# Will this change to a Trainium2 kernel pass its check?

The kernel runs 3 model parts in a row (aimv2, helium, llama1b) on the 8 cores of one Trainium2 chip. It is written with Tile and Bass and kept as a source tree under src/, which a build step joins into one file. The check builds it, runs it in the instruction-level simulator with the race detector on, and compares the outputs with a reference. The source before the change passes.

## The change

~~~diff
--- a/src/common/ring.py
+++ b/src/common/ring.py
@@ -1,16 +1,22 @@
 class Ring:
     def __init__(self, A, banks):
-        self.A, self.banks, self.at, self.credit = A, banks, 0, {}
+        self.A, self.banks, self.at, self.credit, self.kept = A, banks, 0, {}, set()
     def open(self):
         self.credit = {}
     def take(self, engine):
+        while self.banks[self.at % len(self.banks)] in self.kept:
+            self.at += 1
         bank = self.banks[self.at % len(self.banks)]
         self.at += 1
         if bank in self.credit:
             lane, n = self.credit.pop(bank)
             lane.hold(engine, n)
         return bank
+    def keep(self, bank):
+        self.kept.add(bank)
+        return bank
     def free(self, bank, lane):
+        self.kept.discard(bank)
         self.credit[bank] = (lane, lane.n)
         lane.last(self.A.banks[bank])
 
--- a/src/llama1b/project.py
+++ b/src/llama1b/project.py
@@ -16,10 +16,11 @@
     ss = A.f32(other)[0:16, 0:1]
     n = L.pe.up(nc.tensor.matmul(ss, A["l_s16"][:, :], A["l_ones"][:, :], start=True, stop=True))
     L.pe.hold(nc.scalar, n)
-    n = norms.root(nc, A, L, ss, A["l_rs"][:, :], 2048, config.EPS)
+    norms.root(nc, A, L, ss, A["l_rs"][:, :], 2048, config.EPS)
     R.free(other, L.act)
-    bank = R.take(nc.tensor)
-    q = L.pe.up(pe.group(nc, A.f32(bank)[0:16, 0:384], ((A["l_h"][:, j, :], A["l_w"][:, j, :]) for j in range(16))))
+    bank = R.keep(R.take(nc.tensor))
+    L.pe.up(pe.group(nc, A.f32(bank)[0:16, 0:384], ((A["l_h"][:, j, :], A["l_w"][:, j, :]) for j in range(16))))
     L.ends(A, pe="l_h l_w l_s16 l_ones", act="l_rs eps")
-    return bank, q, n
+    L.pe.last(A.banks[bank])
+    return bank
 
--- a/src/llama1b/rope.py
+++ b/src/llama1b/rope.py
@@ -1,9 +1,7 @@
 from concourse import mybir
 from src.common import consts, evac
 ALU = mybir.AluOpType
-def turn(nc, A, L, R, bank, q, rs):
-    L.pe.hold(nc.vector, q)
-    L.act.hold(nc.vector, rs)
+def turn(nc, A, L, R, bank):
     psum, a, b = A.f32(bank)[0:16, :], A["l_a"], A["l_b"]
     x = psum[:, 0:320].rearrange("p (h c e) -> p h c e", h=5, c=2)
     def table(name, c):
--- a/src/llama1b/scores.py
+++ b/src/llama1b/scores.py
@@ -5,7 +5,7 @@
 ACT = mybir.ActivationFunctionType
 X = mybir.AxisListType.X
 def run(nc, A, L, R):
-    new, old = R.take(nc.tensor), R.take(nc.tensor)
+    new, old = R.keep(R.take(nc.tensor)), R.keep(R.take(nc.tensor))
     q = [A["l_Q"][:, a * 64:a * 64 + 64] for a in range(8)]
     pe.group(nc, A.f32(new)[0:64, 0:1], ((q[a], A["l_kn"][:, a:a + 1]) for a in range(8)))
     L.pe.up(pe.group(nc, A.f32(old)[0:64, :], ((q[a], A["l_KT"][:, a, :]) for a in range(8))))
--- a/src/llama1b/stages.py
+++ b/src/llama1b/stages.py
@@ -25,7 +25,10 @@
         projections.gain(nc, A, L)
 def project(K):
     with K.section("llama1b_project") as (nc, A, L, W, R):
-        rope.turn(nc, A, L, R, *projections.run(nc, A, L, R))
+        K.held = projections.run(nc, A, L, R)
+def turn(K):
+    with K.section("llama1b_rope") as (nc, A, L, W, R):
+        rope.turn(nc, A, L, R, K.held)
 def place(K):
     with K.section("llama1b_place") as (nc, A, L, W, R):
         rope.place(nc, A, L, R, 0)
--- a/src/schedule.py
+++ b/src/schedule.py
@@ -33,30 +33,29 @@
         helium.send(K, 0)
         aimv2.result(K, 0)
         aimv2.result(K, 1)
-        K.warm(8)
+        llama.keys(K, range(8))
+        K.warm(4)
         helium.project(K, 1)
         llama.merge(K)
         llama.gain(K)
-        llama.keys(K, range(0, 4))
         helium.turn(K, 1)
         llama.project(K)
-        llama.keys(K, range(4, 8))
-        K.warm(2)
-        llama.place(K)
         for i in (1, 2):
             helium.scores(K, i)
-        llama.scores(K)
         helium.divide(K, 1)
         helium.turn_weights(K, 1)
+        helium.divide(K, 2)
+        helium.mix(K, 1)
+        helium.turn_weights(K, 2)
+        helium.mix(K, 2)
+        llama.turn(K)
+        llama.place(K)
+        llama.scores(K)
         llama.exponents(K)
-        helium.divide(K, 2)
         llama.pairs(K, "V", (0,))
         llama.divide(K)
-        helium.mix(K, 1)
-        helium.turn_weights(K, 2)
         llama.turn_weights(K)
         llama.pairs(K, "V", (1,))
-        helium.mix(K, 2)
         llama.mix(K)
         helium.output(K, 0)
         store(K, outs[0][:, :].rearrange("(i p) n -> p i n", p=128), K.A["a_y0A"][:, :, :])
~~~

## Review

The diff adds a kept set to Ring.take, splits llama.project into project and turn, and moves helium sections between them. From the first hunk of the diff, src/common/ring.py: how do credit, open, take and free work together?

~~~text
$ cat -n src/common/ring.py | sed -n '1,60p'
1	class Ring:
2	    def __init__(self, A, banks):
3	        self.A, self.banks, self.at, self.credit = A, banks, 0, {}
4	    def open(self):
5	        self.credit = {}
6	    def take(self, engine):
7	        bank = self.banks[self.at % len(self.banks)]
8	        self.at += 1
9	        if bank in self.credit:
10	            lane, n = self.credit.pop(bank)
11	            lane.hold(engine, n)
12	        return bank
13	    def free(self, bank, lane):
14	        self.credit[bank] = (lane, lane.n)
15	        lane.last(self.A.banks[bank])
~~~

Ring.take cycles through banks and holds the engine only when credit has the bank; open empties credit; lines 1-15 do not show the callers. From those names: which lines of src/ construct, open, take and free the ring?

~~~text
$ grep -rnE 'Ring\(|\.open\(|\.take\(|R\.free\(|ring\.|\.banks' src
src/aimv2/norm.py:22:        bank = R.take(nc.tensor)
src/aimv2/norm.py:34:        R.free(bank, L.dve)
src/aimv2/output.py:8:    bank = R.take(nc.tensor)
src/aimv2/output.py:14:    R.free(bank, L.act)
src/aimv2/output.py:18:    bank, ks = R.take(nc.tensor), slice(4 * g, 4 * g + 4)
src/aimv2/output.py:27:    R.free(bank, L.dve)
src/aimv2/output.py:36:    bank, width = R.take(nc.tensor), out.shape[1]
src/aimv2/output.py:41:    R.free(bank, L.act)
src/aimv2/mlp.py:10:        bank = R.take(nc.tensor)
src/aimv2/mlp.py:16:    R.free(banks[0][0], L.act)
src/aimv2/mlp.py:20:    R.free(banks[1][0], L.dve)
src/aimv2/mlp.py:26:        bank = R.take(nc.tensor)
src/aimv2/mlp.py:37:            R.free(bank, L.dve)
src/aimv2/mlp.py:41:            R.free(bank, L.act)
src/aimv2/close.py:7:    bank, ks, part = R.take(nc.tensor), slice(4 * p, 4 * p + 4), A[f"a_rp{h}{p}"]
src/aimv2/close.py:13:    R.free(bank, L.dve)
src/aimv2/close.py:27:        bank = R.take(nc.tensor)
src/aimv2/close.py:35:        R.free(bank, L.dve if c else L.act)
src/aimv2/front.py:14:    first = qkv.banks(nc, R)
src/aimv2/front.py:23:    second = qkv.banks(nc, R)
src/aimv2/front.py:37:            mix[i // 2] = R.take(nc.tensor)
src/aimv2/attend.py:6:    bank = R.take(nc.tensor)
src/aimv2/attend.py:10:    L.dve.last(A.banks[bank])
src/aimv2/attend.py:11:    R.free(bank, L.act)
src/aimv2/attend.py:17:    bank = R.take(nc.tensor)
src/aimv2/attend.py:24:    R.free(bank, lane)
src/aimv2/attend.py:37:    R.free(bank, L.dve)
src/aimv2/qkv.py:5:    return {name: R.take(nc.tensor) for name in "kqv"}
src/aimv2/qkv.py:24:    R.free(held[name], lane)
src/common/kit.py:13:        self.W, self.R = stream.Stream(self.nc, self.A, self.L), ring.Ring(self.A, range(7))
src/common/kit.py:27:            self.W.open()
src/common/kit.py:28:            self.R.open()
src/common/arena.py:12:        self.banks = [nc.alloc_psum_tensor(f"bank{i}", (128, 512), F32) for i in range(8)]
src/common/arena.py:33:        return self.banks[b][:, :]
src/common/arena.py:35:        return self.banks[b][:, :].bitcast(BF)
src/common/ring.py:3:        self.A, self.banks, self.at, self.credit = A, banks, 0, {}
src/common/ring.py:7:        bank = self.banks[self.at % len(self.banks)]
src/common/ring.py:15:        lane.last(self.A.banks[bank])
src/common/pe.py:17:    L.pe.last(zeros, A.banks[SPARE])
src/llama1b/stages.py:34:        K.held = scoring.run(nc, A, L, R)
(85 lines in all)
~~~

The ring has banks 0 to 6 (kit.py line 13) and kit.py line 28 opens it; the listing was cut at 40 of 85 lines, so llama and helium frees are not yet shown. From line 28: when does a section clear the credit, and what orders one section after another?

~~~text
$ cat -n src/common/kit.py | sed -n '1,60p'
1	from contextlib import contextmanager
2	from concourse.mybir import EngineType as E
3	from src.common import arena, consts, exchange, lanes, pe, ring, stream
4	RECEIVED = ("a_mixS", "a_hmT0", "a_hmT1", "a_rp00", "a_rp01", "a_rp10", "a_rp11", "a_uT0", "a_uT1", "a_y0A", "h_x20", "h_x21", "h_scoutA", "h_x3A",
5	            "h_mixA0", "h_mixA1", "h_mixA2", "h_y1A0", "h_y1A1", "h_y1A2", "l_rp")
6	class Kit:
7	    def __init__(self, tc, ins, tables):
8	        self.tc, self.nc, self.ins = tc, tc.nc, ins
9	        self.A = arena.Arena(self.nc)
10	        self.A.plan(*tables)
11	        self.table = self.nc.inline_tensor(consts.table(), "consts")
12	        self.L = lanes.Lanes(tc, 12)
13	        self.W, self.R = stream.Stream(self.nc, self.A, self.L), ring.Ring(self.A, range(7))
14	        self.X, self.pid, self.held = None, None, None
15	    @contextmanager
16	    def exchanges(self):
17	        ordered = {E.PE, E.DVE, E.Pool, E.SP}
18	        self.nc.gpsimd.memset(self.A["l_rp"][:, :], 0.0)
19	        with self.tc.manual_schedule(engines=ordered), exchange.opened(self.tc, [self.A[n][:] for n in RECEIVED], 48) as self.X:
20	            yield
21	    def warm(self, count):
22	        with self.section("warm") as (nc, A, L, W, R):
23	            pe.warm(nc, A, L, count)
24	    @contextmanager
25	    def section(self, name):
26	        with self.L.section(name):
27	            self.W.open()
28	            self.R.open()
29	            self.A.ready.clear()
30	            yield self.nc, self.A, self.L, self.W, self.R
~~~

The ring listing of src/ ended before most llama1b and helium lines. From the same names in the diff: in which order do the llama1b files take and free banks?

~~~text
$ grep -rnE 'R\.take\(|R\.free\(|K\.held|held|^def ' src/llama1b
src/llama1b/stages.py:7:def constants(K):
src/llama1b/stages.py:10:def pairs(K, which, halves=(0, 1)):
src/llama1b/stages.py:14:def keys(K, which):
src/llama1b/stages.py:18:def merge(K):
src/llama1b/stages.py:23:def gain(K):
src/llama1b/stages.py:26:def project(K):
src/llama1b/stages.py:29:def place(K):
src/llama1b/stages.py:32:def scores(K):
src/llama1b/stages.py:34:        K.held = scoring.run(nc, A, L, R)
src/llama1b/stages.py:35:def exponents(K):
src/llama1b/stages.py:37:        scoring.exponents(nc, A, L, R, *K.held)
src/llama1b/stages.py:38:def divide(K):
src/llama1b/stages.py:41:def turn_weights(K):
src/llama1b/stages.py:44:def mix(K):
src/llama1b/stages.py:47:def output(K):
src/llama1b/stages.py:51:def total(K):
src/llama1b/mix.py:2:def turn(nc, A, L, R):
src/llama1b/mix.py:3:    bank = R.take(nc.tensor)
src/llama1b/mix.py:9:    R.free(bank, L.act)
src/llama1b/mix.py:11:def run(nc, A, L, R):
src/llama1b/mix.py:12:    bank = R.take(nc.tensor)
src/llama1b/mix.py:27:    R.free(bank, L.dve)
src/llama1b/mix.py:28:    R.free(bank, L.act)
src/llama1b/output.py:2:def parts(nc, A, L, R, at):
src/llama1b/output.py:5:        bank, cols, on = R.take(nc.tensor), slice(n * 512, (n + 1) * 512), "dve" if n % 2 else "act"
src/llama1b/output.py:10:        R.free(bank, L.dve if n % 2 else L.act)
src/llama1b/output.py:14:def residual(nc, A, L, R):
src/llama1b/output.py:17:        bank = R.take(nc.tensor)
src/llama1b/output.py:27:def total(nc, A, L, R, banks):
src/llama1b/output.py:34:        R.free(bank, L.dve if n % 2 else L.act)
src/llama1b/project.py:7:def gain(nc, A, L):
src/llama1b/project.py:14:def run(nc, A, L, R):
src/llama1b/project.py:15:    other = R.take(nc.tensor)
src/llama1b/project.py:20:    R.free(other, L.act)
src/llama1b/project.py:21:    bank = R.take(nc.tensor)
src/llama1b/rope.py:4:def turn(nc, A, L, R, bank, q, rs):
src/llama1b/rope.py:17:    R.free(bank, L.dve)
src/llama1b/rope.py:22:def place(nc, A, L, R, at):
src/llama1b/rope.py:25:    bank = R.take(nc.tensor)
src/llama1b/rope.py:30:    other = R.take(nc.tensor)
(60 lines in all)
~~~

Each section runs Lanes.section and then clears the ring credit (kit.py lines 26-29); the llama1b listing shows K.held written by scores at stages.py line 34. The change also writes K.held in project and reads it in turn. Does any helium line write K.held in between?

~~~text
$ grep -rnE 'held|^def |R\.take\(|R\.free\(|\bheld\b|range\(7\)' src/helium
src/helium/stages.py:4:def project(K, p):
src/helium/stages.py:9:def turn(K, p):
src/helium/stages.py:14:def scores(K, i):
src/helium/stages.py:18:def divide(K, i):
src/helium/stages.py:22:def turn_weights(K, i):
src/helium/stages.py:26:def mix(K, i):
src/helium/stages.py:34:def send(K, i):
src/helium/stages.py:36:def scout(K):
src/helium/stages.py:40:def output(K, i):
src/helium/angles.py:2:def twice(nc, A, L, W):
src/helium/angles.py:6:def turn(nc, A, L, R):
src/helium/angles.py:8:        bank = R.take(nc.tensor)
src/helium/angles.py:14:        R.free(bank, L.act)
src/helium/output.py:4:def scout(nc, A, L, R):
src/helium/output.py:5:    bank = R.take(nc.tensor)
src/helium/output.py:13:    R.free(bank, L.dve)
src/helium/output.py:16:def block(nc, A, L, R, i):
src/helium/output.py:17:    bank, x2 = R.take(nc.tensor), A["h_x21" if i else "h_x20"]
src/helium/output.py:22:    R.free(bank, L.dve)
src/helium/rope.py:4:def turn(nc, A, L, R, part, at):
src/helium/rope.py:14:        bank = R.take(nc.tensor)
src/helium/rope.py:23:        R.free(bank, L.dve)
src/helium/fold.py:5:def gains(nc, A, L, W):
src/helium/fold.py:10:def chunks(nc, A, L, W, name, ks):
src/helium/loads.py:1:def small(nc, A, W, ins):
src/helium/loads.py:5:def raw(nc, A, W, ins, name):
src/helium/loads.py:12:def keys(name):
src/helium/loads.py:14:def output(nc, A, W, ins):
src/helium/attend.py:6:def scores(nc, A, L, R, i, at):
src/helium/attend.py:10:        bank = R.take(nc.tensor)
src/helium/attend.py:16:def exponents(nc, A, L, R, i, banks):
src/helium/attend.py:26:        R.free(bank, L.act)
src/helium/attend.py:27:def divide(nc, A, L, i):
src/helium/attend.py:34:def turn(nc, A, L, R, i, at):
src/helium/attend.py:38:        blocks, bank = range(a, min(a + 4, m)), R.take(nc.tensor)
src/helium/attend.py:44:        R.free(bank, L.dve if a else L.act)
src/helium/attend.py:46:def mix(nc, A, L, R, i, at, scout):
src/helium/attend.py:49:    bank = R.take(nc.tensor)
src/helium/attend.py:58:    R.free(bank, lane)
src/helium/qkv.py:3:def pair(nc, A, L, R, part, first, on):
(45 lines in all)
~~~

Lanes.section in kit.py line 26 is what each section runs in. From that name and from the last, hold, up and ends calls in the diff: how do lanes record the last reader or writer?

~~~text
$ cat -n src/common/lanes.py | sed -n '1,75p'
1	from contextlib import contextmanager
2	class Lane:
3	    def __init__(self, home, name):
4	        self.home, self.sem, self.n, self.seen = home, home.tc.alloc_semaphore(name), 0, {}
5	    def up(self, ins, by=1):
6	        ins.then_inc(self.sem, by)
7	        self.n += by
8	        return self.n
9	    def hold(self, engine, n):
10	        if n > self.seen.get(engine.engine, 0):
11	            engine.wait_ge(self.sem, n)
12	            self.seen[engine.engine] = n
13	    def last(self, *tensors):
14	        self.home.done.setdefault((self.sem, self.n), []).extend(t[:] for t in tensors)
15	class Lanes:
16	    def __init__(self, tc, loads):
17	        self.tc, self.done = tc, None
18	        self.pe, self.act, self.dve, self.pool = (Lane(self, n) for n in ("pe", "act", "dve", "pool"))
19	        self.loads = [Lane(self, f"load{i}") for i in range(loads)]
20	    def ends(self, A, **names):
21	        for lane, text in names.items():
22	            if text:
23	                getattr(self, lane).last(*(A[name] for name in text.split()))
24	    @contextmanager
25	    def section(self, name):
26	        lanes = [self.pe, self.act, self.dve, self.pool, *self.loads]
27	        for lane in lanes:
28	            lane.n, lane.seen = 0, {}
29	        self.done = {}
30	        with self.tc.tile_critical(name=name, done=self.done):
31	            yield
32	            for lane in lanes:
33	                if lane.n:
34	                    self.done.setdefault((lane.sem, lane.n), [])
35	        self.done = None
~~~

No helium line names held, so those files do not overwrite K.held. Lanes.section resets counts and hands a done table of (semaphore, count) to tile_critical. From the helium listing, attend.py line 10 takes banks in a loop and line 26 frees later: how many banks does one section hold at a time, against six left by one kept bank?

~~~text
$ cat -n src/helium/attend.py | sed -n '1,62p'
1	from concourse import mybir
2	from src.common import consts, evac, pe
3	ALU = mybir.AluOpType
4	ACT = mybir.ActivationFunctionType
5	X = mybir.AxisListType.X
6	def scores(nc, A, L, R, i, at):
7	    L.dve.hold(nc.tensor, at)
8	    n, tok, out = (i + 1) * 128, slice(i * 128, (i + 1) * 128), []
9	    for h in range(2):
10	        bank = R.take(nc.tensor)
11	        s = A.f32(bank)
12	        nc.tensor.matmul(s[:, 0:n], A["h_qr"][:, 1 + h, tok], A["h_qr"][:, 0, 0:n], start=True, stop=False)
13	        last = nc.tensor.matmul(s[:, tok], consts.get(A, "ident"), consts.get(A, "mask"), start=False, stop=True)
14	        out.append((bank, L.pe.up(last)))
15	    return out
16	def exponents(nc, A, L, R, i, banks):
17	    n, st = (i + 1) * 128, A[f"h_stat{i}"]
18	    for h, (bank, at) in enumerate(banks):
19	        s = A.f32(bank)[:, 0:n]
20	        L.pe.hold(nc.vector, at)
21	        m = L.dve.up(nc.vector.tensor_reduce(out=st[:, 0, h:h + 1], in_=s, axis=X, op=ALU.max, negate=True))
22	        L.dve.last(A.banks[bank])
23	        L.dve.hold(nc.scalar, m)
24	        L.act.up(nc.scalar.activation(out=A[f"h_p{i}"][:, h, :], in_=s, func=ACT.Exp, bias=st[:, 0, h:h + 1],
25	                                      accum_out=st[:, 1, h:h + 1]))
26	        R.free(bank, L.act)
27	def divide(nc, A, L, i):
28	    st = A[f"h_stat{i}"]
29	    r = L.dve.up(nc.vector.reciprocal(out=st[:, 2, :], in_=st[:, 1, :]))
30	    L.dve.hold(nc.vector, r)
31	    for h in range(2):
32	        p = A[f"h_p{i}"][:, h, :]
33	        L.dve.up(nc.vector.tensor_scalar(out=p, in0=p, scalar1=st[:, 2, h:h + 1], scalar2=None, op0=ALU.mult))
34	def turn(nc, A, L, R, i, at):
35	    L.dve.hold(nc.tensor, at)
36	    m, out = 2 * (i + 1), A[f"h_pT{i}"][:, :, :, :].rearrange("p j h t -> p (j h t)")
37	    for a in range(0, m, 4):
38	        blocks, bank = range(a, min(a + 4, m)), R.take(nc.tensor)
39	        n = L.pe.up(pe.turn(nc, [A.f32(bank)[:, (c - a) * 128:(c - a + 1) * 128] for c in blocks],
40	                            [A[f"h_p{i}"][:, c % 2, (c // 2) * 128:(c // 2) * 128 + 128] for c in blocks], consts.get(A, "ident")))
41	        on = "dve" if a else "act"
42	        L.pe.hold(nc.vector if a else nc.scalar, n)
43	        evac.copy(nc, L, on, out[:, a * 128:blocks[-1] * 128 + 128], A.f32(bank)[:, 0:len(blocks) * 128])
44	        R.free(bank, L.dve if a else L.act)
45	    return L.act.n, L.dve.n
46	def mix(nc, A, L, R, i, at, scout):
47	    L.act.hold(nc.tensor, at[0])
48	    L.dve.hold(nc.tensor, at[1])
49	    bank = R.take(nc.tensor)
50	    out = A.f32(bank)[:, 0:256].rearrange("p (h t) -> p h t", h=2)
51	    n = L.pe.up(pe.group(nc, out, ((A["h_v"][:, j, :], A[f"h_pT{i}"][:, j, :, :]) for j in range(i + 1))))
52	    on, lane = ("dve", L.dve) if scout else ("act", L.act)
53	    L.pe.hold(nc.vector if scout else nc.scalar, n)
54	    if scout:
55	        L.dve.up(nc.vector.tensor_copy(out=A["h_scout"][:, :, :], in_=out[:, :, 1:32:2]))
56	        L.dve.last(A["h_scout"])
57	    evac.copy(nc, L, on, A[f"h_mix{i}"][:, :, :], out)
58	    R.free(bank, lane)
59	    lane.last(A[f"h_mix{i}"])
~~~

From the turn hunk of the diff, llama1b/rope.py loses both holds: which engines read the kept bank and l_rs in that function, and where is the bank freed?

~~~text
$ cat -n src/llama1b/rope.py | sed -n '1,60p'
1	from concourse import mybir
2	from src.common import consts, evac
3	ALU = mybir.AluOpType
4	def turn(nc, A, L, R, bank, q, rs):
5	    L.pe.hold(nc.vector, q)
6	    L.act.hold(nc.vector, rs)
7	    psum, a, b = A.f32(bank)[0:16, :], A["l_a"], A["l_b"]
8	    x = psum[:, 0:320].rearrange("p (h c e) -> p h c e", h=5, c=2)
9	    def table(name, c):
10	        return A[name][:, c, :].unsqueeze(1).to_broadcast((16, 5, 32))
11	    for c in range(2):
12	        L.dve.up(nc.vector.scalar_tensor_tensor(out=a[:, :, c, :], in0=x[:, :, c, :], scalar=A["l_rs"][:, :], in1=table("l_cos", c),
13	                                                op0=ALU.mult, op1=ALU.mult))
14	        n = L.dve.up(nc.vector.scalar_tensor_tensor(out=b[:, :, c, :], in0=x[:, :, 1 - c, :], scalar=A["l_rs"][:, :],
15	                                                    in1=table("l_sin", c), op0=ALU.mult, op1=ALU.mult))
16	    v = L.dve.up(nc.vector.tensor_scalar(out=A["l_v"][:, :], in0=psum[:, 320:384], scalar1=A["l_rs"][:, :], scalar2=None, op0=ALU.mult))
17	    R.free(bank, L.dve)
18	    L.dve.hold(nc.vector, n)
19	    n = L.dve.up(nc.vector.tensor_tensor(out=A["l_qk"][:, :, :], in0=a[:, :, :, :].rearrange("p h c e -> p h (c e)"),
20	                                         in1=b[:, :, :, :].rearrange("p h c e -> p h (c e)"), op=ALU.add))
21	    L.ends(A, dve="l_a l_b l_rs l_cos l_sin l_qk l_v")
22	def place(nc, A, L, R, at):
23	    one = consts.get(A, "ident", 16)[:, 0:16]
24	    L.dve.hold(nc.tensor, at)
25	    bank = R.take(nc.tensor)
26	    ps = A.f32(bank)[0:64, :]
27	    for g in range(5):
28	        last = nc.tensor.matmul(ps[:, g * 16:(g + 1) * 16], A["l_qk"][:, g, :], one, start=True, stop=True)
29	    n = L.pe.up(last)
30	    other = R.take(nc.tensor)
31	    vx = A.f32(other)[0:64, 0:64]
32	    v = L.pe.up(nc.tensor.matmul(vx, consts.get(A, "rep", 16), A["l_v"][:, :], start=True, stop=True))
33	    heads = ps[:, 0:64].rearrange("p (g b two) -> p b g two", g=4, two=2)
34	    L.pe.hold(nc.vector, n)
35	    for par in range(2):
36	        rows = slice(64 * par, 64 * par + 64)
37	        block = A["l_Q"][rows, :].rearrange("p (a b) -> p a b", b=72)[:, :, 4 * par:4 * par + 4]
38	        L.dve.up(nc.vector.tensor_copy(out=block, in_=heads[:, :, :, par]))
39	    for par in range(2):
40	        n = L.dve.up(nc.vector.tensor_copy(out=A["l_kn"][64 * par:64 * par + 64, :], in_=ps[:, 64 + par:80:2]))
41	    R.free(bank, L.dve)
42	    L.pe.hold(nc.scalar, v)
43	    evac.copy(nc, L, "act", A["l_vx"][:, :, :], vx.unsqueeze(1).to_broadcast((64, 2, 64)))
44	    R.free(other, L.act)
45	    L.pe.last(A["l_qk"], A["l_v"], A["consts"])
46	    L.act.last(A["l_vx"])
47	    L.dve.last(A["l_Q"], A["l_kn"])
~~~

From the scores hunk of the diff and stages.py line 34: the banks new and old are now kept, so where are both freed?

~~~text
$ cat -n src/llama1b/scores.py | sed -n '1,50p'
1	from concourse import mybir
2	from src.common import consts, pe
3	from src.llama1b import config
4	ALU = mybir.AluOpType
5	ACT = mybir.ActivationFunctionType
6	X = mybir.AxisListType.X
7	def run(nc, A, L, R):
8	    new, old = R.take(nc.tensor), R.take(nc.tensor)
9	    q = [A["l_Q"][:, a * 64:a * 64 + 64] for a in range(8)]
10	    pe.group(nc, A.f32(new)[0:64, 0:1], ((q[a], A["l_kn"][:, a:a + 1]) for a in range(8)))
11	    L.pe.up(pe.group(nc, A.f32(old)[0:64, :], ((q[a], A["l_KT"][:, a, :]) for a in range(8))))
12	    L.pe.last(A["l_Q"], A["l_kn"], A["l_KT"], A.banks[new], A.banks[old])
13	    return new, old
14	def exponents(nc, A, L, R, new, old):
15	    st, p, s, sn = A["l_stat"], A["l_p"], A.f32(old)[0:64, :], A.f32(new)[0:64, 0:1]
16	    L.dve.up(nc.vector.tensor_reduce(out=st[:, 0:1], in_=s, axis=X, op=ALU.max))
17	    L.dve.up(nc.vector.tensor_copy(out=st[:, 1:2], in_=sn))
18	    R.free(new, L.dve)
19	    L.dve.last(A.banks[old])
20	    L.dve.hold(nc.vector, L.dve.n)
21	    n = L.dve.up(nc.vector.tensor_scalar(out=st[:, 2:3], in0=st[:, 0:1], scalar1=st[:, 1:2], scalar2=-config.SCALE, op0=ALU.max, op1=ALU.mult))
22	    L.dve.hold(nc.scalar, n)
23	    L.act.up(nc.scalar.activation(out=p[:, :], in_=s, func=ACT.Exp, bias=st[:, 2:3], scale=config.SCALE, accum_out=st[:, 3:4]))
24	    R.free(old, L.act)
25	    L.act.up(nc.scalar.activation(out=st[:, 4:5], in_=st[:, 1:2], func=ACT.Exp, bias=st[:, 2:3], scale=config.SCALE))
26	    L.ends(A, act="l_p l_stat", dve="l_stat")
27	def divide(nc, A, L):
28	    st, p, one = A["l_stat"], A["l_p"], consts.get(A, "ident", 64)[:, 0:64]
29	    L.dve.hold(nc.vector, L.dve.up(nc.vector.tensor_tensor(out=st[:, 5:6], in0=st[:, 3:4], in1=st[:, 4:5], op=ALU.add)))
30	    L.dve.hold(nc.vector, L.dve.up(nc.vector.reciprocal(out=st[:, 6:7], in_=st[:, 5:6])))
31	    L.dve.up(nc.vector.tensor_scalar(out=p[:, :], in0=p[:, :], scalar1=st[:, 6:7], scalar2=None, op0=ALU.mult))
32	    L.dve.last(p)
33	    L.dve.up(nc.vector.tensor_scalar(out=A["l_dg"][:, :], in0=one, scalar1=st[:, 4:5], scalar2=st[:, 6:7], op0=ALU.mult, op1=ALU.mult))
34	    L.ends(A, dve="l_stat l_dg consts")
~~~

Helium scores takes two banks per section and mix one, and exponents frees both score banks. Open: bytes of l_rs, live longer over the helium sections, and of l_KT, written earlier. From rope.py and scores.py names: where are these tiles placed, who else lies there, and who writes l_KT?

~~~text
$ grep -rnE 'l_KT|\bl_rs|l_cos|h_pT|h_mix[0-9{]|h_p[0-9{]|h_qr|l_K[^Tn]|h_stat|overlay|reuse' src
src/common/layout.py:3:     ("a_sil0", "a_sil1", "a_hid0", "a_hid1", "l_K2", "l_V", "l_w")),
src/common/layout.py:6:    (("a_wo",), ("l_KT", "l_wo")),
src/common/layout.py:8:     ("h_qb", "h_t2", "h_qr", "h_p0", "h_p1", "h_p2", "l_wk", "l_pT", "l_dg", "l_vx", "l_M", "l_kn", "l_a", "l_b")),
src/common/layout.py:9:    (("l_K",), ("h_pT1", "h_pT2", "l_p")),
src/llama1b/config.py:7:    ("l_g", (128, 16), BF), ("l_cs", (16, 2, 32), BF), ("l_cos", (16, 2, 32), F32), ("l_sin", (16, 2, 32), F32),
src/llama1b/config.py:8:    ("l_K", (128, 16, 4, 64), BF), ("l_V", (128, 16, 4, 64), BF), ("l_K2", (128, 8, 4, 2, 64), BF), ("l_V20", (128, 4, 4, 2, 64), BF),
src/llama1b/config.py:10:    ("l_KT", (128, 8, 512), BF), ("l_h", (128, 16, 16), BF), ("l_sq", (128, 16, 16), F32), ("l_s16", (128, 16), F32),
src/llama1b/config.py:11:    ("l_ones", (128, 1), F32), ("l_rs", (16, 1), F32), ("l_a", (16, 5, 2, 32), F32), ("l_b", (16, 5, 2, 32), F32),
src/llama1b/project.py:19:    n = norms.root(nc, A, L, ss, A["l_rs"][:, :], 2048, config.EPS)
src/llama1b/project.py:23:    L.ends(A, pe="l_h l_w l_s16 l_ones", act="l_rs eps")
src/llama1b/rope.py:12:        L.dve.up(nc.vector.scalar_tensor_tensor(out=a[:, :, c, :], in0=x[:, :, c, :], scalar=A["l_rs"][:, :], in1=table("l_cos", c),
src/llama1b/rope.py:14:        n = L.dve.up(nc.vector.scalar_tensor_tensor(out=b[:, :, c, :], in0=x[:, :, 1 - c, :], scalar=A["l_rs"][:, :],
src/llama1b/rope.py:16:    v = L.dve.up(nc.vector.tensor_scalar(out=A["l_v"][:, :], in0=psum[:, 320:384], scalar1=A["l_rs"][:, :], scalar2=None, op0=ALU.mult))
src/llama1b/rope.py:21:    L.ends(A, dve="l_a l_b l_rs l_cos l_sin l_qk l_v")
src/llama1b/cache.py:9:        L.pool.up(nc.gpsimd.tensor_copy(out=A["l_cos"][:, c, :], in_=A["l_cs"][:, 0, :]))
src/llama1b/cache.py:11:    L.pool.last(A["l_cs"], A["l_cos"], A["l_sin"])
src/llama1b/cache.py:19:    out = A["l_K2"][:, 4 * c:4 * c + 4, :, :, :] if which == "K" else A[f"l_V2{c}"][:, :, :, :, :]
src/llama1b/cache.py:22:    L.dve.last(A["l_" + which], A["l_K2" if which == "K" else f"l_V2{c}"])
src/llama1b/cache.py:28:                        [A["l_K2"][:, a, j, :, :].rearrange("p two e -> p (two e)") for j in range(4)], consts.get(A, "ident")))
src/llama1b/cache.py:31:    evac.copy(nc, L, on, A["l_KT"][:, a, :], out)
src/llama1b/cache.py:33:    lane.last(A["l_KT"])
src/llama1b/cache.py:34:    L.pe.last(A["l_K2"], A["consts"])
src/llama1b/scores.py:11:    L.pe.up(pe.group(nc, A.f32(old)[0:64, :], ((q[a], A["l_KT"][:, a, :]) for a in range(8))))
src/llama1b/scores.py:12:    L.pe.last(A["l_Q"], A["l_kn"], A["l_KT"], A.banks[new], A.banks[old])
src/helium/stages.py:13:        L.ends(A, pe="h_qb consts", act="h_v", dve="h_qb h_t2 h_qr h_csT")
src/helium/stages.py:17:        L.ends(A, pe="h_qr consts", act=f"h_p{i} h_stat{i}", dve=f"h_stat{i}")
src/helium/stages.py:21:        L.ends(A, dve=f"h_p{i} h_stat{i}")
src/helium/stages.py:25:        L.ends(A, pe=f"h_p{i} consts", act=f"h_pT{i}", dve=f"h_pT{i}" if i == 2 else "")
src/helium/stages.py:29:        L.ends(A, pe=f"h_v h_pT{i}")
src/helium/stages.py:35:    K.X.move(K.A[f"h_mixA{i}"][:, :, :, :], K.A[f"h_mix{i}"][:, :, :], repeat="R p h t -> S p R h t")
src/helium/config.py:9:    ("h_qb", (128, 4, 384), BF), ("h_t2", (128, 3, 384), BF), ("h_qr", (128, 3, 384), BF),
src/helium/config.py:15:    TENSORS += [(f"h_stat{_i}", (128, 3, 2), F32), (f"h_p{_i}", (128, 2, _n), BF), (f"h_pT{_i}", (128, _i + 1, 2, 128), BF),
src/helium/config.py:16:                (f"h_mix{_i}", (128, 2, 128), BF), (f"h_mixA{_i}", (128, 8, 2, 128), BF),
src/helium/rope.py:7:    qb, t2, qr = (A[n][:, 0:3, tok] for n in ("h_qb", "h_t2", "h_qr"))
src/helium/attend.py:12:        nc.tensor.matmul(s[:, 0:n], A["h_qr"][:, 1 + h, tok], A["h_qr"][:, 0, 0:n], start=True, stop=False)
src/helium/attend.py:17:    n, st = (i + 1) * 128, A[f"h_stat{i}"]
src/helium/attend.py:24:        L.act.up(nc.scalar.activation(out=A[f"h_p{i}"][:, h, :], in_=s, func=ACT.Exp, bias=st[:, 0, h:h + 1],
src/helium/attend.py:28:    st = A[f"h_stat{i}"]
src/helium/attend.py:32:        p = A[f"h_p{i}"][:, h, :]
src/helium/attend.py:36:    m, out = 2 * (i + 1), A[f"h_pT{i}"][:, :, :, :].rearrange("p j h t -> p (j h t)")
(44 lines in all)
~~~

layout.py lines 3 to 9 hold tile groups: l_KT stands beside a_wo at line 6, l_a with helium tiles at line 8, l_K beside h_pT1 and h_pT2 at line 9; cache.py line 31 writes l_KT. From those lines: which groups share bytes?

~~~text
$ cat -n src/common/layout.py | sed -n '1,40p'
1	REGIONS = (
2	    (("a_x", "a_hs", "a_hT", "a_wq", "a_wk", "a_wv", "a_qT", "a_kT", "a_v", "a_mixT"),
3	     ("a_sil0", "a_sil1", "a_hid0", "a_hid1", "l_K2", "l_V", "l_w")),
4	    (("a_p",), ("a_yp00", "a_yp01"), ("a_rows0",)),
5	    (("a_pT",), ("a_yp10", "a_yp11"), ("a_rows1",)),
6	    (("a_wo",), ("l_KT", "l_wo")),
7	    (("h_wq", "h_wk", "h_wv"),
8	     ("h_qb", "h_t2", "h_qr", "h_p0", "h_p1", "h_p2", "l_wk", "l_pT", "l_dg", "l_vx", "l_M", "l_kn", "l_a", "l_b")),
9	    (("l_K",), ("h_pT1", "h_pT2", "l_p")),
10	    (("a_wg", "a_wu", "a_wd"), ("l_V20", "l_V21", "l_yp", "l_qk", "l_v"), ("l_y2",)),
11	)
~~~

The schedule hunk of the diff starts at src/schedule.py line 33, with pairs and loads likely earlier. From that hunk: which sections and loads stand before the moved keys, and is the last use of a_wo ahead of the writes of l_KT?

~~~text
$ cat -n src/schedule.py | sed -n '1,80p'
1	from src.aimv2 import config as a_config
2	from src.aimv2 import stages as aimv2
3	from src.common import consts, kit
4	from src.helium import config as h_config
5	from src.helium import stages as helium
6	from src.llama1b import config as l_config
7	from src.llama1b import stages as llama
8	def run(tc, ins, outs):
9	    K = kit.Kit(tc, ins, (consts.TENSORS, a_config.TENSORS, h_config.TENSORS, l_config.TENSORS))
10	    with K.exchanges():
11	        aimv2.attention(K)
12	        llama.constants(K)
13	        aimv2.output(K)
14	        aimv2.first_up(K)
15	        aimv2.down(K, 0, 0)
16	        aimv2.down(K, 0, 1)
17	        aimv2.second_up(K)
18	        aimv2.last_loads(K)
19	        aimv2.down(K, 1, 0)
20	        aimv2.down(K, 1, 1)
21	        K.warm(12)
22	        helium.project(K, 0)
23	        helium.turn(K, 0)
24	        helium.scores(K, 0)
25	        helium.divide(K, 0)
26	        aimv2.rows(K, 0)
27	        helium.turn_weights(K, 0)
28	        helium.mix(K, 0)
29	        aimv2.close(K)
30	        aimv2.rows(K, 1)
31	        llama.pairs(K, "K")
32	        helium.scout(K)
33	        helium.send(K, 0)
34	        aimv2.result(K, 0)
35	        aimv2.result(K, 1)
36	        K.warm(8)
37	        helium.project(K, 1)
38	        llama.merge(K)
39	        llama.gain(K)
40	        llama.keys(K, range(0, 4))
41	        helium.turn(K, 1)
42	        llama.project(K)
43	        llama.keys(K, range(4, 8))
44	        K.warm(2)
45	        llama.place(K)
46	        for i in (1, 2):
47	            helium.scores(K, i)
48	        llama.scores(K)
49	        helium.divide(K, 1)
50	        helium.turn_weights(K, 1)
51	        llama.exponents(K)
52	        helium.divide(K, 2)
53	        llama.pairs(K, "V", (0,))
54	        llama.divide(K)
55	        helium.mix(K, 1)
56	        helium.turn_weights(K, 2)
57	        llama.turn_weights(K)
58	        llama.pairs(K, "V", (1,))
59	        helium.mix(K, 2)
60	        llama.mix(K)
61	        helium.output(K, 0)
62	        store(K, outs[0][:, :].rearrange("(i p) n -> p i n", p=128), K.A["a_y0A"][:, :, :])
63	        store_block(K, outs, 0)
64	        llama.output(K)
65	        helium.output(K, 1)
66	        helium.output(K, 2)
67	        store_block(K, outs, 1)
68	        llama.total(K)
69	        store_block(K, outs, 2)
70	        store(K, outs[2][:, :], K.A["l_y2"][:, :])
71	def store(K, out, src):
72	    with K.tc.If(K.pid == 0):
73	        K.nc.sync.dma_start(out=out, in_=src)
74	def store_block(K, outs, i):
75	    store(K, outs[1][i * 128:(i + 1) * 128, :], K.A[f"h_y1A{i}"][:, :, :].rearrange("p r n -> p (r n)"))
~~~

aimv2.output (line 13) stands before the new keys position, likely as the last a_wo use. layout.py shows alternatives within a region. layout.py puts l_K (alternative one) before h_pT1 at line 9, and pairs K is at schedule.py line 31. Internals of tile_critical, cache.py and helium/stages.py lines 26 to 35 were not read in full and stay open.

## Verdict

1. The change keeps ring banks across sections, splits the rotary work from llama.project, moves llama.keys earlier and llama.place and llama.scores later.
2. Kept bank: nine helium takes now separate project and turn (two per scores, one and two in turn_weights, one per mix; attend.py 9-10, 37-38, 49). Seven banks would wrap, but take skips the kept one. rope.py 17 frees it.
3. Two takes or fewer per helium section between project and turn need no more than the six banks left. The kept new and old are freed at scores.py 18 and 24.
4. Lost waits: rope.turn formerly held DVE on PE and ACT counts. Now done records from L.pe.last(bank) and ends act="l_rs eps" serve tile_critical (lanes.py 13-14, 30). Its internals are unread; this is the weightiest risk, weighed as likely sound.
5. K.held: the grep of src/helium shows no writer, and llama.scores writes it after turn reads it.
6. Bytes: l_rs is in no shared region. l_KT shares with a_wo (layout.py 6), whose output section at schedule.py 13 is earlier; that this is its last use is likely. l_K precedes h_pT1 and h_pT2 through pairs at line 31.
7. Keys over eight: the eighth take may meet credit; each free follows its evacuation, so likely no cycle. Exchange order in helium.mix is open; relative order of helium sends stays.
Outcome: passes.

Forecast: passes.

## The check

~~~text
tile_stack_aimv2_helium_llama1b.py: 43 modules, 1438 lines
Relative error of output 0 in the simulator: 3.955e-03
Relative error of output 1 in the simulator: 6.541e-03
Relative error of output 2 in the simulator: 7.869e-03
1 passed
~~~

## What the pass rests on

The check passed with three relative errors below 0.01, but it does not by itself answer whether tile_critical and the unread files are safe in general. The change's own guard of the project bank is R.keep in src/llama1b/project.py. What does the check report when the bank is only taken there and not kept?

R.keep in project.py guards the PSUM bank b with the q, k and v sums until rope.turn reads it. Without it, seven banks rotate: scores 1 and 2 take b+1 to b+4, turn_weights 1 takes b+5, mix 1 takes b+6, and turn_weights 2 takes b again. Its transposes overwrite the sums before rope.turn reads them. The tensor is the same, so the uninitialized-read check likely stays silent, and section order likely leaves no race; the Llama result should be wrong.

~~~diff
--- a/src/llama1b/project.py
+++ b/src/llama1b/project.py
@@ -18,7 +18,7 @@
     L.pe.hold(nc.scalar, n)
     norms.root(nc, A, L, ss, A["l_rs"][:, :], 2048, config.EPS)
     R.free(other, L.act)
-    bank = R.keep(R.take(nc.tensor))
+    bank = R.take(nc.tensor)
     L.pe.up(pe.group(nc, A.f32(bank)[0:16, 0:384], ((A["l_h"][:, j, :], A["l_w"][:, j, :]) for j in range(16))))
     L.ends(A, pe="l_h l_w l_s16 l_ones", act="l_rs eps")
     L.pe.last(A.banks[bank])
~~~

Likely wrong values: the build and the run should finish without a race or deadlock report, outputs 0 and 1 should keep their errors of about 0.004 and 0.007, and output 2 should miss its tolerance.

~~~text
tile_stack_aimv2_helium_llama1b.py: 43 modules, 1438 lines
Relative error of output 0 in the simulator: 3.955e-03
Relative error of output 1 in the simulator: 6.541e-03
Relative error of output 2 in the simulator: 1.844e-01
E   AssertionError: relative error 1.843778e-01 > 2e-2 in output 2
E   assert 0.18437775213706956 < 0.02
1 failed
~~~

## Why

The project section puts its sums in a PSUM bank that rope.turn reads in a later section. Between them, helium scores, turn_weights and mix for 1 and 2 make nine takes from a ring of seven banks. R.keep in src/llama1b/project.py makes Ring.take skip that bank until R.free in src/llama1b/rope.py. The changed kernel passed; with only that keep removed, output 2 failed with relative error 0.184 against 0.02. By the take order, the first take of turn_weights 2 then returns the bank; the runs do not isolate that step, nor test the keeps in src/llama1b/scores.py, the l_rs ordering or the earlier llama.keys.

The versions in which no take between project's sums and rope.turn returned their bank passed; the one in which the take order returned it gave a wrong output 2.

Read before the verdict: src/common/ring.py:1-60, src/common/kit.py:1-60, src/common/lanes.py:1-75, src/helium/attend.py:1-62, src/llama1b/rope.py:1-60, src/llama1b/scores.py:1-50, src/common/layout.py:1-40, src/schedule.py:1-80.
